# Will this change to a Trainium2 kernel pass its check?

The kernel runs 3 model parts in a row (w2v, aftf, olmo1) on the 8 cores of one Trainium2 chip. It is written with Tile and Bass and kept as a source tree under src/, which a build step joins into one file. The check builds it, runs it in the instruction-level simulator with the race detector on, and compares the outputs with a reference. The source before the change passes.

## The change

~~~diff
--- a/src/olmo1/plan.py
+++ b/src/olmo1/plan.py
@@ -1,7 +1,7 @@
 from src.common.types import BF16, F32
 KB = 1024
 AT = {"gate00": 0, "gate01": 8, "up00": 46, "up01": 54, "gate10": 16, "gate11": 86, "up10": 8, "up11": 54}
-SPAN = {"gate00": (3, 15), "up00": (3, 15), "gate01": (3, 6), "up01": (3, 6), "gate10": (13, 16), "up10": (8, 16), "gate11": (13, 16), "up11": (8, 16)}
+SPAN = {"gate00": (3, 15), "up00": (2, 15), "gate01": (3, 6), "up01": (2, 6), "gate10": (13, 16), "up10": (8, 16), "gate11": (13, 16), "up11": (8, 16)}
 DOWN = {"dn00": (70, 13), "dn01": (78, 13), "dn10": (165, 16), "dn11": (26, 16)}
 PLAN = {
     **{n: (o * KB, (128, 8, 512), BF16, *SPAN[n]) for n, o in AT.items()},
--- a/src/schedule.py
+++ b/src/schedule.py
@@ -29,23 +29,23 @@
     load.entered(K)
     consts.make(K)
     qkv.zeros(K)
-    load_(K, "late_rows", load.late_rows(K) + aftf_load.rows(K))
+    load_(K, "late_rows", load.late_rows(K) + load.project(K) + aftf_load.rows(K))
     K.read_rank()
-    with exchange.round_of(K, 5, "h0_1", "mixA_d", "hA_d", "pA_d0", "pA_d1"):
+    with exchange.round_of(K, 6, "h0_1", "mixA_d", "mixB_d", "hA_d", "pA_d0", "pA_d1"):
         w2v_enter.rows_first(K)
         gather(K, "h0_1", "h0_s")
         both = attend.Attend(K, (w2v.A, w2v.B))
-        rest = qkv.Rest(K, load.project(K) + load.kept(K) + load.after(K) + load.up(K) + load.down(K) + olmo1_load.vectors(K))
+        rest = qkv.Rest(K, load.kept(K) + load.up(K) + load.down(K) + olmo1_load.gate_up(K, "up00", "up01") + load.after(K) + olmo1_load.vectors(K))
         attend.steps(K, both, 12, rest, head=lambda s: w2v_enter.tiles(K, s))
-        scatter(K, "mixA_d", "mixA_s", later=True)()
-        attend.steps(K, both, 5, rest, kept=attend.FLIPS, loads=olmo1_load.gate_up(K, "up00", "up01"))
+        scatter(K, "mixA_d", "mixA_s")
+        attend.steps(K, both, 4, rest)
         project.matmuls(K, A, olmo1_load.gate_up(K, "gate00", "gate01"))
         project.statistics(K, A)
         aftf_load.columns(K)
         project.norm(K, A)
         project.columns(K, A)
-        gather(K, "hA_d", "hA_s", later=True)()
-        attend.steps(K, both, 7)
+        gather(K, "hA_d", "hA_s")
+        attend.steps(K, both, 6)
         project.bias(K, A)
         tables.load(K, ACTF.Gelu_apprx_tanh)
         olmo1_load.cast(K)
@@ -59,8 +59,8 @@
         attend.steps(K, both, 4)
         near.weigh(K)
         pA()
-    with exchange.round_of(K, 6, "mixB_d", "x1_d", "hB_d", "mix2_d", "h2_d0", "h2_d1"):
         scatter(K, "mixB_d", "mixB_s")
+    with exchange.round_of(K, 5, "x1_d", "hB_d", "mix2_d", "h2_d0", "h2_d1"):
         finish.run(K, A, ("stg2", 0), aftf_load.late(K)[:1])
         near.flip(K)
         enter.run(K, a["yA"])
--- a/src/w2v/attend.py
+++ b/src/w2v/attend.py
@@ -12,7 +12,7 @@
         yield q - g.spans[b][0], q // 256, q % 256 // 32, (stop - q) // 32
         q = stop
 FLIPS = (4, 6)
-BREAK = 4
+BREAK = 2
 class Attend:
     def __init__(self, K, groups):
         self.K, self.s, self.i = K, None, 0
--- a/src/w2v/plan.py
+++ b/src/w2v/plan.py
@@ -52,7 +52,7 @@
     "bd1": (68 * KB, (96, 1024), BF16, 0, 13),
     "st1": (62 * KB + 512, (128, 6, 16), F32, 0, 1),
     "stg1": (197 * KB + 768, (128, 2, 16), F32, 4, 13),
-    "att1": (63 * KB, (128, 24, 4), F32, 2, 6),
+    "att1": (63 * KB, (128, 22, 4), F32, 2, 6),
     "zg": (64 * KB, (96, 1024), BF16, 4, 7),
 }
 
--- a/src/w2v/qkv.py
+++ b/src/w2v/qkv.py
@@ -38,9 +38,9 @@
 def parity(cols, odd):
     return cols.rearrange("p (i two) -> p i two", two=2)[:, :, odd]
 class Rest:
-    CHUNKS = {2: (2, 1), 3: (2, 1), 4: (2, 1), 5: (2, 1), 12: (3, 0), 13: (0, 1), 14: (0, 1), 15: (0, 1)}
-    WARM = {0: 3, 1: 7, 6: 2, 7: 2, 9: 2, 10: 3, 13: 2, 14: 2, 15: 2, 16: 5}
-    NEEDS = (5, 11, 12)
+    CHUNKS = {2: (2, 1), 3: (2, 1), 4: (2, 1), 5: (2, 1), 8: (1, 1), 9: (1, 0), 12: (0, 1), 13: (0, 1), 14: (0, 1)}
+    WARM = {0: 3, 1: 7, 6: 2, 7: 2, 12: 2, 13: 2, 14: 2, 15: 2}
+    NEEDS = (5, 10, 11, 15)
     def __init__(self, K, loads):
         self.K, self.h0, self.h1, self.marks, self.loads = K, K.A["h0_0"], K.A["h0_1"], [], loads
         self.free = {5: [], 7: []}
~~~

## Review

The diff moves attend steps, loads and exchange rounds in src/schedule.py. This look, from the first hunk there, asks in what order loads, attend steps and scatters stand around the two exchange rounds.

~~~text
$ cat -n src/schedule.py | sed -n '1,80p'
1	from src.aftf import enter, mix, near
2	from src.aftf import groups as aftf_groups
3	from src.aftf import load as aftf_load
4	from src.aftf import plan as aftf_plan
5	from src.common import arena, consts, exchange, finish, mlp, project, stores, tables
6	from src.common.context import Kernel
7	from src.common.types import ACTF
8	from src.olmo1 import down, gateup
9	from src.olmo1 import enter as olmo1_enter
10	from src.olmo1 import fold as olmo1_fold
11	from src.olmo1 import load as olmo1_load
12	from src.olmo1 import plan as olmo1_plan
13	from src.w2v import attend, load, qkv
14	from src.w2v import enter as w2v_enter
15	from src.w2v import config as w2v
16	from src.w2v import plan as w2v_plan
17	from src.w2v.groups import GROUP
18	PLAN = {**consts.PLAN, **w2v_plan.PLAN, **aftf_plan.PLAN, **olmo1_plan.PLAN}
19	def run(tc, ins, outs):
20	    nc = tc.nc
21	    with nc.sbuf_tensor("arena", [128, arena.SIZE // 4], arena.F32) as slab:
22	        K = Kernel(tc, ins, outs, arena.Arena(nc, slab, PLAN))
23	        with tc.manual_schedule():
24	            stages(K)
25	def stages(K):
26	    a, load_ = K.A, K.stream.issue
27	    A, B, (C, D), P = GROUP["A"], GROUP["B"], aftf_groups.STRIPES, aftf_groups.PROJECT
28	    load_(K, "first", load.first(K))
29	    load.entered(K)
30	    consts.make(K)
31	    qkv.zeros(K)
32	    load_(K, "late_rows", load.late_rows(K) + aftf_load.rows(K))
33	    K.read_rank()
34	    with exchange.round_of(K, 5, "h0_1", "mixA_d", "hA_d", "pA_d0", "pA_d1"):
35	        w2v_enter.rows_first(K)
36	        gather(K, "h0_1", "h0_s")
37	        both = attend.Attend(K, (w2v.A, w2v.B))
38	        rest = qkv.Rest(K, load.project(K) + load.kept(K) + load.after(K) + load.up(K) + load.down(K) + olmo1_load.vectors(K))
39	        attend.steps(K, both, 12, rest, head=lambda s: w2v_enter.tiles(K, s))
40	        scatter(K, "mixA_d", "mixA_s", later=True)()
41	        attend.steps(K, both, 5, rest, kept=attend.FLIPS, loads=olmo1_load.gate_up(K, "up00", "up01"))
42	        project.matmuls(K, A, olmo1_load.gate_up(K, "gate00", "gate01"))
43	        project.statistics(K, A)
44	        aftf_load.columns(K)
45	        project.norm(K, A)
46	        project.columns(K, A)
47	        gather(K, "hA_d", "hA_s", later=True)()
48	        attend.steps(K, both, 7)
49	        project.bias(K, A)
50	        tables.load(K, ACTF.Gelu_apprx_tanh)
51	        olmo1_load.cast(K)
52	        fold = olmo1_fold.Fold(K, 0)
53	        olmo1_fold.steps(K, fold)
54	        mlp.run(K, A, range(4), loads=aftf_load.positions(K) + aftf_load.early(K) + aftf_load.after(K) + aftf_load.up(K) + aftf_load.down(K))
55	        mlp.run(K, A, downs=range(4), dve=False)
56	        scatter(K, "pA_d0", "pA_s0")
57	        mlp.run(K, A, downs=range(4, 8), dve=False)
58	        pA = scatter(K, "pA_d1", "pA_s1", later=True)
59	        attend.steps(K, both, 4)
60	        near.weigh(K)
61	        pA()
62	    with exchange.round_of(K, 6, "mixB_d", "x1_d", "hB_d", "mix2_d", "h2_d0", "h2_d1"):
63	        scatter(K, "mixB_d", "mixB_s")
64	        finish.run(K, A, ("stg2", 0), aftf_load.late(K)[:1])
65	        near.flip(K)
66	        enter.run(K, a["yA"])
67	        project.columns(K, aftf_groups.ENTER)
68	        x1 = gather(K, "x1_d", "x1_s", later=True)
69	        project.matmuls(K, B)
70	        project.statistics(K, B)
71	        project.norm(K, B)
72	        project.columns(K, B)
73	        x1()
74	        gather(K, "hB_d", "hB_s")
75	        project.bias(K, B)
76	        mix.run(K, aftf_load.late(K)[1:])
77	        scatter(K, "mix2_d", "mix2_s")
78	        mlp.run(K, B, (0, 1))
79	        project.matmuls(K, P, olmo1_load.gate_up(K, "up11", "up10"))
80	        project.statistics(K, P)
~~~

The order is shown: the old attend calls take 12, 5, 7 and 4 steps, 28 together; the new ones take 12, 4, 6 and 4, 26 together. Hazards opened: steps left over, the 22-row att1, lost kept and loads arguments. From the hunk on BREAK this look asks how steps and rows are used.

~~~text
$ cat -n src/w2v/attend.py | sed -n '1,75p'
1	from src.common.section import section
2	from src.common.types import ACTF, ALU, AX
3	from src.w2v.config import BLOCK
4	from src.w2v.load import BV
5	def units(g, b):
6	    q0, n = g.spans[b]
7	    return [(g, b, e, q0 + 128 * i, 128 * i) for i in range(n // 128) for e in range(2)] + [(g, b, None, q0 + n - 64, n - 64)]
8	def pieces(g, b):
9	    q, end = g.spans[b][0], sum(g.spans[b])
10	    while q < end:
11	        stop = min(end, (q // 256 + 1) * 256)
12	        yield q - g.spans[b][0], q // 256, q % 256 // 32, (stop - q) // 32
13	        q = stop
14	FLIPS = (4, 6)
15	BREAK = 4
16	class Attend:
17	    def __init__(self, K, groups):
18	        self.K, self.s, self.i = K, None, 0
19	        first, second = ([u for b in range(2) for u in units(g, b)] for g in groups)
20	        self.todo = first + [None] * BREAK + second
21	        self.exps, self.scaled, self.flipped, self.copied, self.mixed = [], [], [], [], []
22	    def into(self, s):
23	        self.s = s
24	    def ends(self, i):
25	        if not 0 <= i < len(self.todo) or not self.todo[i]:
26	            return False
27	        after = self.todo[i + 1] if i + 1 < len(self.todo) else None
28	        return not after or after[:2] != self.todo[i][:2]
29	    def at(self, i):
30	        return self.todo[i] if 0 <= i < len(self.todo) else None
31	    def step(self, rest=None):
32	        K, s, i, n = self.K, self.s, self.i, len(self.todo)
33	        if self.at(i - 4):
34	            self.copied.append(copy(K, s, self.todo[i - 4], i - 4, *self.flipped[i - 4]))
35	        elif 0 <= i - 4 < n:
36	            self.copied.append(self.copied[-1])
37	        if rest:
38	            rest.go(s, i, 0)
39	        if self.at(i):
40	            self.exps.append(weigh(K, s, self.todo[i], i, self.exps[-2:-1], [m for m, _ in self.flipped[i - 4 : i - 3]]))
41	        elif i < n:
42	            self.exps.append(self.exps[-1])
43	        if rest:
44	            rest.go(s, i, 1)
45	        if self.at(i - 3):
46	            self.flipped.append(flip(K, s, i - 3, FLIPS[(i - 3) % 2], self.scaled[i - 3], self.copied[-2:-1]))
47	        elif 0 <= i - 3 < n:
48	            self.flipped.append((self.flipped[-1][0], FLIPS[(i - 3) % 2]))
49	        if rest:
50	            rest.go(s, i, 2)
51	        if self.at(i - 1):
52	            self.scaled.append(scale(K, s, i - 1, self.exps[i - 1]))
53	        elif 0 <= i - 1 < n:
54	            self.scaled.append(self.scaled[-1])
55	        if self.ends(i - 4):
56	            self.mixed.append(mix(K, s, *self.todo[i - 4][:2], self.copied[-2:], self.mixed[-1:]))
57	        self.i += 1
58	def weigh(K, s, unit, i, pair_free, p_free):
59	    nc, a = K.nc, K.A
60	    g, b, e, q0, _ = unit
61	    q, pair, p, att = a["q" + g.name], a.pair[i % 2], a[f"p{i % 4}"], a["att1"]
62	    st = att[:, i, :]
63	    s.pe.wait(*pair_free)
64	    for half in range(2):
65	        c = BLOCK * b + 320 * half
66	        for e1 in (0, 1) if e is None else (e,):
67	            rows, kT = slice(64 * e1, 64 * e1 + 64), a[f"kT{e1}"]
68	            out, cols = (pair[rows, half, 0:320], slice(q0, q0 + 64)) if e is None else (pair[:, half, 0:320], slice(q0, q0 + 128))
69	            step = nc.tensor.matmul(out, lhsT=q[:, cols], rhs=kT[:, c : c + 320], start=True, stop=True)
70	    s.dve.wait(s.pe.tick(step))
71	    top = s.dve.tick(nc.vector.tensor_reduce(out=st[:, 0:1], in_=pair[:, :, 0:320], axis=AX.XY, op=ALU.max, negate=True))
72	    s.act.wait(top, *p_free)
73	    out = p[:, :].rearrange("p (h c) -> p h c", h=2)
74	    s.last(s.pe, q, a["kT0"], a["kT1"])
75	    s.last(s.act, pair, att, p)
~~~

The diff of src/schedule.py shows qkv.Rest receiving a reordered list of loads with olmo1_load.gate_up inside. From the hunk on CHUNKS, WARM and NEEDS, this look asks whether the new tables still cover each chunk of queries, keys and values.

~~~text
$ cat -n src/w2v/qkv.py | sed -n '1,80p'
1	from src.common import warm
2	from src.common.types import ACTF, ALU
3	from src.w2v.config import BLOCK
4	from src.w2v.load import BK, BQ
5	def features(K, ps, w, cols):
6	    for k in range(8):
7	        step = K.nc.tensor.matmul(ps, lhsT=K.A[w][:, k, :], rhs=cols(k), start=k == 0, stop=k == 7)
8	    return step
9	def values(K, ps, cols):
10	    for k in range(8):
11	        step = K.nc.tensor.matmul(ps, lhsT=cols(k), rhs=K.A["wv1"][:, k, :], start=k == 0, stop=k == 7)
12	    return step
13	def zeros(K):
14	    for e in range(2):
15	        K.nc.gpsimd.memset(K.A[f"kT{e}"][64 - 64 * e : 128 - 64 * e, :], 0.0)
16	def keys(K, s, clock, c, n, ps, full):
17	    nc = K.nc
18	    clock.wait(full)
19	    for e in range(2):
20	        kT, rows = K.A[f"kT{e}"], slice(64 * e, 64 * e + 64)
21	        out, bias = kT[rows, c : c + n], K.A["vec0"][rows, BK : BK + 1]
22	        if clock is s.act:
23	            step = nc.scalar.activation(out=out, in_=ps[rows, :], func=ACTF.Identity, bias=bias)
24	        else:
25	            step = nc.vector.tensor_scalar(out=out, in0=ps[rows, :], scalar1=bias, scalar2=None, op0=ALU.add)
26	        s.last(clock, kT, K.A["vec0"])
27	    return clock.tick(step)
28	def queries(K, s, g, c, n, ps, full):
29	    q, b = K.A["q" + g], K.A["vec0"][:, BQ : BQ + 1]
30	    s.dve.wait(full)
31	    s.last(s.dve, q, K.A["vec0"])
32	    return s.dve.tick(K.nc.vector.tensor_scalar(out=q[:, c : c + n], in0=ps, scalar1=b, scalar2=0.125, op0=ALU.add, op1=ALU.mult))
33	def valued(K, s, clock, t, n, ps, full):
34	    clock.wait(full)
35	    s.last(clock, K.A["v"])
36	    copy = K.nc.scalar.copy if clock is s.act else K.nc.vector.tensor_copy
37	    return clock.tick(copy(K.A["v"][:, t : t + n, :], ps.rearrange("p (t f) -> p t f", f=128)))
38	def parity(cols, odd):
39	    return cols.rearrange("p (i two) -> p i two", two=2)[:, :, odd]
40	class Rest:
41	    CHUNKS = {2: (2, 1), 3: (2, 1), 4: (2, 1), 5: (2, 1), 12: (3, 0), 13: (0, 1), 14: (0, 1), 15: (0, 1)}
42	    WARM = {0: 3, 1: 7, 6: 2, 7: 2, 9: 2, 10: 3, 13: 2, 14: 2, 15: 2, 16: 5}
43	    NEEDS = (5, 11, 12)
44	    def __init__(self, K, loads):
45	        self.K, self.h0, self.h1, self.marks, self.loads = K, K.A["h0_0"], K.A["h0_1"], [], loads
46	        self.free = {5: [], 7: []}
47	        self.pieces = self.all()
48	    def go(self, s, i, place):
49	        K, self.s = self.K, s
50	        n = self.CHUNKS.get(i, (0, 0))[place] if place < 2 else 0
51	        for _ in range(n):
52	            next(self.pieces)
53	        if not place and i in self.NEEDS:
54	            s.pe.wait(*self.marks)
55	        if place == 2 and i in self.WARM:
56	            bank = 7 if 5 < i < 12 else 5
57	            s.pe.wait(*self.free[bank])
58	            warm.matmuls(K, K.A.bank(bank), self.WARM[i])
59	            s.last(s.pe, K.A["ident"], K.A.pair[bank // 2])
60	    def project(self, bank, cols, w, tokens, by, block=1):
61	        ps = self.K.A.bank(bank)[:, cols]
62	        self.s.pe.wait(*self.free[bank])
63	        for k in range(8):
64	            step = self.K.nc.tensor.matmul(ps, lhsT=self.K.A[w][:, k, :], rhs=tokens(k), start=k == 0, stop=k == 7)
65	            if k < 7 and k % by == by - 1:
66	                yield
67	        self.full = self.s.pe.tick(step)
68	        self.s.last(self.s.pe, self.K.A[w], self.K.A[f"h0_{block}"])
69	    def ready(self, bank, mark):
70	        self.free[bank] = [mark]
71	        self.s.last(mark[0], self.K.A.pair[bank // 2])
72	        self.marks.append(mark)
73	    def all(self):
74	        K, h0, h1 = self.K, self.h0, self.h1
75	        first, rest = (lambda k: h1[:, :, 80 * k : 80 * k + 64]), (lambda k: h1[:, :, 80 * k + 64 : 80 * k + 80])
76	        five, seven = K.A.bank(5), K.A.bank(7)
77	        yield from self.project(7, slice(0, 512), "wk1", first, 2)
78	        K.stream.put(K, self.s, self.loads, self.full)
79	        self.ready(7, keys(K, self.s, self.s.act, BLOCK, 512, seven, self.full))
80	        yield
~~~

The earlier look showed one att1 row per entry of todo, BREAK empty entries between groups, and CHUNKS driving one generator, with the whole list of marks awaited at NEEDS and a bank's free marks before PE uses that bank again. This look reads on in Rest.all and asks which pieces fall at which new step, and which readers could meet unmarked writes.

~~~text
$ cat -n src/w2v/qkv.py | sed -n '73,135p'
73	    def all(self):
74	        K, h0, h1 = self.K, self.h0, self.h1
75	        first, rest = (lambda k: h1[:, :, 80 * k : 80 * k + 64]), (lambda k: h1[:, :, 80 * k + 64 : 80 * k + 80])
76	        five, seven = K.A.bank(5), K.A.bank(7)
77	        yield from self.project(7, slice(0, 512), "wk1", first, 2)
78	        K.stream.put(K, self.s, self.loads, self.full)
79	        self.ready(7, keys(K, self.s, self.s.act, BLOCK, 512, seven, self.full))
80	        yield
81	        yield from self.project(5, slice(0, 128), "wk1", rest, 8)
82	        yield
83	        yield from self.project(5, slice(128, 320), "wq1", lambda k: self.some(k, 1), 8)
84	        keys(K, self.s, self.s.dve, BLOCK + 512, 128, five[:, 0:128], self.full)
85	        self.ready(5, queries(K, self.s, "A", 320, 192, five[:, 128:320], self.full))
86	        yield
87	        yield from self.project(7, slice(0, 512), "wv1", first, 2)
88	        self.transposed(7, seven, 0, 512)
89	        yield
90	        yield from self.project(5, slice(0, 128), "wv1", rest, 8)
91	        self.transposed(5, five[:, 0:128], 512, 128)
92	        yield
93	        s, vT, ps = self.s, K.A["vT"], K.A.half(7)[:, 0:640]
94	        s.pe.wait(*self.free[5], *self.free[7])
95	        for t in range(5):
96	            step = K.nc.tensor.transpose(ps[:, 128 * t : 128 * t + 128], vT[:, 128 * t : 128 * t + 128], K.A["ident"][:, :])
97	        s.last(s.pe, vT, K.A["ident"])
98	        s.last(s.act, vT)
99	        self.ready(7, valued(K, s, s.act, 5, 5, ps, s.pe.tick(step)))
100	        yield
101	        yield from self.project(7, slice(0, 320), "wq1", lambda k: parity(h0[:, k, :], 0), 3, block=0)
102	        self.ready(7, queries(K, self.s, "B", 0, 320, seven[:, 0:320], self.full))
103	        yield
104	        yield from self.project(7, slice(0, 192), "wq1", lambda k: self.some(k, 0), 8)
105	        yield
106	        yield from self.project(7, slice(192, 320), "wq1", lambda k: h1[:, 6:8, 80 * k : 80 * k + 64], 8)
107	        yield
108	        yield from self.project(7, slice(320, 448), "wq1", rest, 8)
109	        self.ready(7, queries(K, self.s, "B", 320, 448, seven[:, 0:448], self.full))
110	        yield
111	    def some(self, k, odd):
112	        return self.h1[:, 0:6, 80 * k : 80 * k + 64].rearrange("p r (i two) -> p r i two", two=2)[:, :, :, odd]
113	    def transposed(self, bank, ps, c, n):
114	        self.s.act.wait(self.full)
115	        self.ready(bank, self.s.act.tick(self.K.nc.scalar.copy(self.K.A["vT"][:, c : c + n], ps)))
~~~

From attend.py the functions units and pieces take spans of each group, and weigh reads q, kT0 and kT1 by them. This look asks what spans and BLOCK are, so that steps, columns and the length of todo can be counted.

~~~text
$ cat -n src/w2v/config.py | sed -n '1,40p'
1	from dataclasses import dataclass
2	from concourse import bass
3	D, HEADS, HD, HID = 1024, 16, 64, 4096
4	BLOCK, BLOCKS, TOKENS = 640, 2, 1280
5	EPS = 1e-5
6	@dataclass(frozen=True)
7	class Group:
8	    name: str
9	    stripes: tuple
10	    spans: tuple
11	    @property
12	    def tokens(self):
13	        return 256 * len(self.stripes)
14	    @property
15	    def mine(self):
16	        return 32 * len(self.stripes)
17	A = Group("A", ((1, 2), (513, 2)), ((0, 320), (320, 192)))
18	B = Group("B", ((0, 2), (512, 2), (1024, 1)), ((0, 320), (320, 448)))
19	def rows(ap, first, step, start, n):
20	    if step == 1:
21	        return ap[bass.ds(start + first, n), :]
22	    return ap.rearrange("(n two) d -> n two d", two=2)[bass.ds(start + first // 2, n), first % 2, :]
~~~

The look at src/w2v/attend.py stopped inside weigh at line 75, and its function steps takes head, kept and loads in src/schedule.py. This look reads the rest of the file and asks how sections open and which banks flip, copy and mix touch.

~~~text
$ cat -n src/w2v/attend.py | sed -n '76,150p'
76	    return s.act.tick(nc.scalar.activation(out=out, in_=pair[:, :, 0:320], func=ACTF.Exp, bias=st[:, 0:1], scale=1.0, accum_out=st[:, 1:2]))
77	def scale(K, s, i, ready):
78	    nc, p, att = K.nc, K.A[f"p{i % 4}"], K.A["att1"]
79	    st = att[:, i, :]
80	    s.dve.wait(ready)
81	    s.dve.wait(s.dve.tick(nc.vector.reciprocal(st[:, 2:3], st[:, 1:2])))
82	    s.last(s.dve, p, att)
83	    return s.dve.tick(nc.vector.tensor_scalar(out=p[:, :], in0=p[:, :], scalar1=st[:, 2:3], scalar2=None, op0=ALU.mult))
84	def flip(K, s, i, bank, ready, bank_free):
85	    nc, p, ps = K.nc, K.A[f"p{i % 4}"], K.A.half(bank)
86	    s.pe.wait(ready, *bank_free)
87	    for r in range(5):
88	        step = nc.tensor.transpose(ps[:, 128 * r : 128 * r + 128], p[:, 128 * r : 128 * r + 128], K.A["ident"][:, :])
89	    s.last(s.pe, p, K.A["ident"], K.A.pair[bank // 2])
90	    return s.pe.tick(step), bank
91	def copy(K, s, unit, i, ready, bank):
92	    nc, a = K.nc, K.A
93	    _, b, e, _, c = unit
94	    cols = a.half(bank)[:, 0:640].rearrange("p (r t) -> p r t", r=5)
95	    clock, put = (s.dve, nc.vector.tensor_copy) if i % 4 == 3 else (s.act, nc.scalar.copy)
96	    clock.wait(ready)
97	    for e1 in (0, 1) if e is None else (e,):
98	        pT, n = a[f"pT{2 * b + e1}"], 64 if e is None else 128
99	        step = put(pT[:, :, c : c + n], cols[:, :, 64 * e1 : 64 * e1 + 64] if e is None else cols)
100	        s.last(clock, pT, a.pair[bank // 2])
101	    return clock.tick(step)
102	def mix(K, s, g, b, ready, bank_free):
103	    nc, a, n = K.nc, K.A, g.spans[b][1]
104	    out, mixed = a.bank(5)[:, 0:n], a[f"mix{g.name}_s"]
105	    s.pe.wait(*ready, *bank_free)
106	    for r in range(5):
107	        for e in range(2):
108	            rows, pT = slice(64 * e, 64 * e + 64), a[f"pT{2 * b + e}"]
109	            step = nc.tensor.matmul(out[rows, :], lhsT=a["v"][:, 5 * b + r, rows], rhs=pT[:, r, 0:n], start=r == 0, stop=r == 4)
110	            s.last(s.pe, pT, a["v"])
111	    s.dve.wait(s.pe.tick(step))
112	    for c, h, s0, ns in pieces(g, b):
113	        dst, src = mixed[:, s0 : s0 + ns, 32 * h : 32 * h + 32], out[:, c : c + 32 * ns].rearrange("p (s i) -> p s i", i=32)
114	        step = nc.vector.tensor_scalar(out=dst, in0=src, scalar1=a["vec1"][:, BV : BV + 1], scalar2=None, op0=ALU.add)
115	    s.last(s.dve, mixed, a["vec1"], a.pair[2])
116	    return s.dve.tick(step)
117	def steps(K, attend, n, rest=None, kept=FLIPS[:1], head=None, loads=()):
118	    with section(K, f"attend{attend.i}") as s:
119	        if head:
120	            head(s)
121	        attend.into(s)
122	        for i in range(n):
123	            attend.step(rest)
124	            if i == 0:
125	                K.stream.put(K, s, loads, (s.pe, s.pe.n))
126	    assert len(attend.copied) == len(attend.flipped) or attend.flipped[-1][1] in kept, "the transposes of a paused unit would be lost"
~~~

Group A holds 5 and 3 units, B 5 and 7, so todo is 8+2+12=22: att1 fits and 26 steps finish. Lines 77 to 110 yield 18 pieces; steps 8 and 9 finish B's first queries before NEEDS 10, 12 to 14 the rest before 15. Open: bank 4 at the pause, warm matmuls in bank 5 at step 12, earlier up00. From the plan hunk: what occupies 46 to 62 KB?

~~~text
$ cat -n src/w2v/plan.py | sed -n '1,60p'
1	from src.common.types import BF16, F32
2	KB = 1024
3	PLAN = {
4	    **{f"xt{t}": ((46 + 2 * t) * KB, (128, 1024), BF16, 0, 0) for t in range(5)},
5	    "xe1": (56 * KB, (80, 1024), BF16, 0, 0),
6	    "sq": (147 * KB + 512, (128, 4, 1024), BF16, 0, 0),
7	    "h0_s": (58 * KB, (128, 8, 80), BF16, 0, 1),
8	    "h0_0": (0, (128, 8, 640), BF16, 0, 2),
9	    "h0_1": (10 * KB, (128, 8, 640), BF16, 0, 2),
10	    "wq1": (121 * KB, (128, 8, 128), BF16, 0, 2),
11	    "wk1": (123 * KB, (128, 8, 128), BF16, 0, 2),
12	    "wv1": (125 * KB, (128, 8, 128), BF16, 0, 2),
13	    "vT": (190 * KB, (128, 640), BF16, 1, 2),
14	    "qA": (135 * KB, (128, 512), BF16, 0, 6),
15	    "qB": (136 * KB, (128, 768), BF16, 0, 6),
16	    "kT0": (137 * KB + 512, (128, 1280), BF16, 0, 5),
17	    "kT1": (159 * KB, (128, 1280), BF16, 0, 5),
18	    "v": (140 * KB, (128, 10, 128), BF16, 0, 6),
19	    "p0": (142 * KB + 512, (128, 640), BF16, 2, 6),
20	    "p1": (142 * KB + 1792, (128, 640), BF16, 2, 6),
21	    "p2": (142 * KB + 3072, (128, 640), BF16, 2, 6),
22	    "p3": (142 * KB + 4352, (128, 640), BF16, 2, 6),
23	    **{f"pT{i}": ((181 * KB, 147 * KB + 512)[i // 2] + 4480 * (i % 2), (128, 5, 448), BF16, 2, 6) for i in range(4)},
24	    "wo1": (70 * KB, (128, 8, 1024), BF16, 0, 7),
25	    "wup1": (86 * KB, (128, 8, 512), BF16, 0, 9),
26	    "wdn1": (94 * KB, (128, 4, 1024), BF16, 0, 11),
27	    "xA": (102 * KB, (64, 1024), F32, 0, 8),
28	    "xB": (106 * KB, (96, 1024), F32, 0, 13),
29	    "xAb": (110 * KB, (64, 1024), BF16, 0, 5),
30	    "xBb": (195 * KB, (96, 1024), BF16, 0, 9),
31	    "mixA_s": (114 * KB, (128, 8, 64), BF16, 2, 4),
32	    "mixA_d": (115 * KB, (128, 8, 64), BF16, 0, 4),
33	    "mixB_s": (116 * KB, (128, 8, 96), BF16, 3, 7),
34	    "mixB_d": (117 * KB + 512, (128, 8, 96), BF16, 0, 7),
35	    "hA_s": (121 * KB, (128, 8, 64), BF16, 4, 6),
36	    "hB_s": (122 * KB, (128, 8, 96), BF16, 7, 9),
37	    "hA_d": (127 * KB, (128, 8, 512), BF16, 0, 6),
38	    "hB_d": (143 * KB, (128, 8, 768), BF16, 7, 9),
39	    "hidA": (159 * KB, (128, 4, 512), BF16, 6, 6),
40	    "hidB": (159 * KB, (128, 4, 768), BF16, 9, 11),
41	    **{f"pA_s{h}": (165 * KB + 4096 * h, (128, 8, 256), BF16, 6, 8) for h in range(2)},
42	    **{f"pA_d{h}": (173 * KB + 4096 * h, (128, 8, 256), BF16, 0, 8) for h in range(2)},
43	    **{f"pB_s{h}": (181 * KB + 6144 * h, (128, 8, 384), BF16, 11, 13) for h in range(2)},
44	    **{f"pB_d{h}": (143 * KB + 6144 * h, (128, 8, 384), BF16, 11, 13) for h in range(2)},
45	    "yA": (193 * KB, (64, 1024), BF16, 8, 10),
46	    "yB": (195 * KB, (96, 1024), BF16, 13, 14),
47	    "rows0": (22 * KB, (1, 2304), BF16, 0, 0),
48	    "rows1": (27 * KB, (1, 2688), BF16, 0, 1),
49	    "vec0": (198 * KB + 576, (128, 18), F32, 0, 2),
50	    "vec1": (197 * KB, (128, 40), F32, 0, 13),
51	    "bo1": (66 * KB, (1, 1024), BF16, 0, 7),
52	    "bd1": (68 * KB, (96, 1024), BF16, 0, 13),
53	    "st1": (62 * KB + 512, (128, 6, 16), F32, 0, 1),
54	    "stg1": (197 * KB + 768, (128, 2, 16), F32, 4, 13),
55	    "att1": (63 * KB, (128, 24, 4), F32, 2, 6),
56	    "zg": (64 * KB, (96, 1024), BF16, 4, 7),
57	}
~~~

Copy index 11 runs on DVE (11 % 4 is 3) while the mix after index 14 awaits copies 13 and 14 on ACT; copy 11 runs at step 15, before the pause, and flip 13 at step 16, after it. From the pause of bank 4 in front of project.matmuls, this look asks which banks src/common/project.py names.

~~~text
$ grep -rnE 'def |bank|pair|half|section|put|wait|last' src/common/project.py
2:from src.common.section import section
4:def matmuls(K, p, loads=()):
7:    with section(K, "project_" + p.x) as s:
8:        for half, bank in enumerate(p.halves):
9:            ps, cols = a.bank(bank)[0:T, :], slice(512 * half, 512 * half + 512)
12:                s.last(s.pe, a["ones"], a[p.bias_row])
15:                if half == r == 0:
16:                    K.stream.put(K, s, loads, s.pe.tick(mm))
17:            s.free(s.pe.tick(mm), a.pair[bank // 2])
18:        s.last(s.pe, mix, w)
19:def statistics(K, p):
22:    with section(K, "stats_" + p.x) as s:
23:        for half, bank in enumerate(p.halves):
24:            ps, cols = a.bank(bank), slice(512 * half, 512 * half + 512)
25:            s.dve.wait(s.dve.tick(nc.vector.tensor_tensor(out=x[:, cols], in0=xb[:, cols], in1=ps[0:T, :], op=ALU.add)))
26:            s.last(s.dve, a.pair[bank // 2])
27:            ready = s.dve.tick(nc.vector.bn_stats(out=sc[:, 2 + 6 * half : 8 + 6 * half], in_=x[:, cols]))
29:        s.last(s.dve, x, xb)
30:        s.last(s.pool, a["power"], a[p.scratch])
31:def norm(K, p):
34:    with section(K, "norm_" + p.x) as s:
36:        s.last(s.dve, x, z, a[p.scratch])
37:def bias(K, p):
39:    with section(K, "bias_" + p.x) as s:
41:        s.last(s.pool, x, after)
42:def columns(K, p):
45:    with section(K, "columns_" + p.h) as s:
46:        for half, clock in enumerate((s.dve, s.act)):
47:            ps, chunks = a.half(p.banks[half]), (range(5), range(5, 8))[half]
51:            clock.wait(s.pe.tick(step))
55:                if half:
60:            s.last(clock, h, vec, a.pair[p.banks[half] // 2])
61:        s.last(s.pe, z, a["ident"])
~~~

The first hunk also moves mixB_d into the first round and drops later=True from scatter and gather. This look, from exchange.round_of and scatter in src/schedule.py, asks how rounds, counts and waits are built in the exchange file.

~~~text
$ grep -rnE '[a-z]' src/common/exchange.py
1:from contextlib import contextmanager
2:from concourse import mybir
3:from concourse.replica_groups import get_cc_xor_peer_info
4:from src.common.section import whole
5:from src.common.types import CORES, GROUPS
6:@contextmanager
7:def round_of(K, transfers, *filled):
8:    outs = [whole(K.A[n]) for n in filled]
9:    with K.tc.collective(replica_groups=GROUPS, shared_outs=outs, sems=transfers) as cc:
10:        K.round = (cc, iter(cc.sems))
11:        yield
12:        assert next(K.round[1], None) is None, "the round has transfers left"
13:def send(K, dst, src, later, **how):
14:    cc, sems = K.round
15:    arrived = next(sems)
16:    with K.nc.named_scope("send_" + src.tensor.name):
17:        inc = cc.remote_dma_broadcast_einops(dst, src, remote_sem=arrived, **how)
18:        if later:
19:            return lambda: cc.wait_inc(arrived, inc, acquire=[dst], block_collective=True)
20:        cc.wait_inc(arrived, inc, acquire=[dst])
21:def gather(K, dst, src, later=False):
22:    flat = src if len(src.shape) == 2 else src.rearrange("p k t -> p (k t)")
23:    return send(K, dst, flat, later, repeat="R p c -> S p R c")
24:def scatter(K, dst, src, later=False):
25:    return send(K, dst, src, later, rearrange="R p S c -> S p R c")
26:def to_root(K, dst, parts, queue):
27:    cc, sems = K.round
28:    arrived = next(sems)
29:    for place, src in parts(0):
30:        queue.dma_start(out=place, in_=src)
31:    for arm in K.tc.SwitchCoreId([mybir.EngineType.Pool], n=128):
32:        rank = arm.logical % CORES
33:        if rank:
34:            peer = get_cc_xor_peer_info(arm.logical, rank)
35:            for place, src in parts(rank):
36:                cc.remote_dma(place, src, remote_sem=arrived, pid=peer.peer_pid, routing_id=peer.peer_routing_id, dma_engine_mask=peer.peer_dma_mask)
37:        else:
38:            masks = [get_cc_xor_peer_info(arm.logical + r, r).peer_dma_mask for r in range(1, CORES)]
39:            cc.wait_entry_barrier(synchronizes=[whole(dst)])
40:            cc.wait_inc(arrived, len(parts(0)) * sum(m.bit_count() for m in masks), acquire=[whole(dst)])
~~~

src/w2v/plan.py shows 46 to 62 KB held by xt, xe1 and h0_s up to stage 1, so stage 2 is free there among its tiles. Project's banks are fields: halves and banks. The four-step call pauses with unit 12 flipped into bank 4. Which banks do the group definitions give, and which other plan lines lie in 46 to 62 KB?

~~~text
$ grep -rnE 'halves *[=:]|banks *[=:]|GROUP = |GROUP\[|Projec|bank\([0-9]|half\([0-9]|[( ](4[4-9]|5[0-9]|6[01]) ?(\*|\+|,)|def (gate_up|project|after|kept|up|down|vectors|late_rows|rows)\(' src
src/olmo1/down.py:8:            ps = a.bank(2 * half + ch % 2)
src/olmo1/down.py:21:    ps = a.half(6)[:, 0:256]
src/olmo1/down.py:34:        ps = a.bank(4)[:, 0 : 32 * tiles]
src/olmo1/down.py:43:            rows = a.half(6 + n0 // 8)[0:32, 0 : 128 * min(8, tiles - n0)]
src/olmo1/plan.py:3:AT = {"gate00": 0, "gate01": 8, "up00": 46, "up01": 54, "gate10": 16, "gate11": 86, "up10": 8, "up11": 54}
src/olmo1/enter.py:19:            ps = a.half(4 + half)
src/olmo1/load.py:1:def vectors(K):
src/olmo1/load.py:6:def gate_up(K, *names):
src/olmo1/load.py:13:def down(K, *names):
src/schedule.py:27:    A, B, (C, D), P = GROUP["A"], GROUP["B"], aftf_groups.STRIPES, aftf_groups.PROJECT
src/common/warm.py:9:        s.pe.tick(matmuls(K, K.A.bank(7), n))
src/common/mlp.py:12:        return self.K.A.bank(6 + (self.i - 1) % 2)[:, 0:n]
src/common/mlp.py:16:def up(K, s, p, banks, tiles):
src/common/mlp.py:31:def down(K, s, p, banks, tiles, dve=True):
src/common/mlp.py:50:        banks = Banks(K, s)
src/common/finish.py:18:            ps, cols = a.half(2 + h)[rows, 0:512], slice(512 * h, 512 * h + 512)
src/aftf/mix.py:5:def project(K, s, bank, w, bias_row=None):
src/aftf/mix.py:42:        he = flip(K, s, a.half(3)[:, 0:512], heT, heN, heavy, s.dve, nc.vector.tensor_copy)
src/aftf/mix.py:43:        hv = flip(K, s, a.half(0)[:, 0:512], hvT, hvN, both, s.act, nc.scalar.copy)
src/aftf/mix.py:45:        part = s.dve.tick(nc.vector.reciprocal(rden[:, :], a.bank(4)))
src/aftf/mix.py:55:            step = nc.vector.tensor_tensor(out=dst[:, h], in0=two(rden), in1=two(a.bank(5)), op=ALU.mult)
src/aftf/groups.py:3:ENTER = SimpleNamespace(T=MINE, at=0, z="zg2", h="x1_s", vec="vec2", gain=GA, bias=BA, banks=(4, 5))
src/aftf/groups.py:4:PROJECT = SimpleNamespace(T=MINE, mix="mix2_d", w="wo2", bias_row=None, halves=(0, 2), xb="xC", x="xC", z="zg2", scratch="stg2", row=1, eps=EPS, after="bd2")
src/aftf/groups.py:7:        T=32, at=32 * h, z="zg2", h=f"h2_s{h}", vec="vec2", gain=GM, bias=BM, banks=((4, 5), (0, 2))[h], hd=f"h2_d{h}", wup="wup2", hid=f"hid2_{h}", bup=BUP,
src/aftf/near.py:24:            ps = a.half(6 + r % 2)
src/aftf/load.py:7:def rows(K):
src/aftf/load.py:12:        ps, c = a.bank(5)[:, 0:39], ROW["b_k"]
src/aftf/load.py:18:def after(K):
src/aftf/load.py:24:def up(K):
src/aftf/load.py:26:def down(K):
src/w2v/config.py:19:def rows(ap, first, step, start, n):
src/w2v/groups.py:7:        T=g.mine, mix=f"mix{n}_d", w="wo1", bias_row="bo1", halves=((0, 2), (6, 7))["AB".index(n)], xb=f"x{n}b", x="x" + n, z="zg", h=f"h{n}_s", scratch="stg1", row="AB".index(n), vec="vec1", gain=GM, bias=BM, eps=EPS,
src/w2v/groups.py:8:        after="bd1", banks=banks, hd=f"h{n}_d", wup="wup1", hid="hid" + n, bup=BUP, wdn="wdn1", ps=f"p{n}_s", pd=f"p{n}_d", y="y" + n, at=0,
src/w2v/groups.py:10:GROUP = {"A": names(A, (5, 7)), "B": names(B, (4, 5))}
src/w2v/plan.py:4:    **{f"xt{t}": ((46 + 2 * t) * KB, (128, 1024), BF16, 0, 0) for t in range(5)},
src/w2v/plan.py:5:    "xe1": (56 * KB, (80, 1024), BF16, 0, 0),
src/w2v/plan.py:7:    "h0_s": (58 * KB, (128, 8, 80), BF16, 0, 1),
src/w2v/enter.py:12:        early, late = a.bank(7)[:, 0:18], a.bank(6)[:, 0:21]
src/w2v/enter.py:13:        warm.matmuls(K, a.bank(5), 6)
src/w2v/enter.py:26:        warm.matmuls(K, a.bank(5), 4)
(59 lines in all)
~~~

Project A uses banks 0 and 2, its columns 5 and 7, so unit 12 in bank 4 survives that pause; no plan line printed puts another tile at 46 to 62 KB in stage 2. Dropping later=True drops block_collective in exchange.send line 19. What do the libraries do with that argument?

~~~text
$ grep -rnE 'block_collective|def collective\(|def wait_inc\(|shared_outs' lib/concourse
(library or docs, not printed)
~~~

Open: warm matmuls in bank 5 at step 12 after the mix of step 11, and up00 and up01 in stage 2. From section, last, put and Arena, named in the files read, this look asks what Arena asserts and how section opens.

~~~text
$ grep -rnE 'def (section|last|free|put|issue|enter|take|tick|wait|whole|__getattr__|__getitem__|matmuls|open|close)\(|critical|tile_critical|SPAN|stage|release|acquire|slot|overlap|assert|class (Arena|Stream|Section)|add_dep|dma_start' src/common
src/common/warm.py:2:def matmuls(K, ps, n):
src/common/section.py:3:def whole(t):
src/common/section.py:8:    def tick(self, step):
src/common/section.py:12:    def wait(self, *marks):
src/common/section.py:17:class Section:
src/common/section.py:23:    def free(self, mark, *tensors):
src/common/section.py:25:    def last(self, clock, *tensors):
src/common/section.py:28:    def close(self):
src/common/section.py:35:def section(K, name):
src/common/section.py:37:    with K.nc.named_scope(name), K.tc.tile_critical(name=name, done=done):
src/common/arena.py:13:        assert hi <= SIZE and lo % 32 == 0, f"{n} ends at {hi}"
src/common/arena.py:15:            assert hi <= lo2 or hi2 <= lo or b < a2 or b2 < a, f"{n} and {n2} share bytes in stages {max(a, a2)}..{min(b, b2)}"
src/common/arena.py:16:class Arena:
src/common/arena.py:24:    def __getitem__(self, name):
src/common/stream.py:3:class Stream:
src/common/stream.py:7:    def put(self, K, s, loads, *marks):
src/common/stream.py:15:            K.nc.sync.dma_start(out=dst, in_=src, allow_slow_non_contiguous=bool(slow)).then_inc(sem, 16)
src/common/stream.py:18:    def issue(self, K, name, loads):
src/common/mlp.py:9:    def take(self, n):
src/common/project.py:4:def matmuls(K, p, loads=()):
src/common/exchange.py:12:        assert next(K.round[1], None) is None, "the round has transfers left"
src/common/exchange.py:19:            return lambda: cc.wait_inc(arrived, inc, acquire=[dst], block_collective=True)
src/common/exchange.py:20:        cc.wait_inc(arrived, inc, acquire=[dst])
src/common/exchange.py:30:        queue.dma_start(out=place, in_=src)
src/common/exchange.py:40:            cc.wait_inc(arrived, len(parts(0)) * sum(m.bit_count() for m in masks), acquire=[whole(dst)])
src/common/stores.py:12:            K.nc.sync.dma_start(out=dst, in_=src)
~~~

The grep in lib/ pointed to tile.py lines 734 to 806 and open_sends.py line 656: for a semaphore that is not a kept one, wait_inc without block_collective is announced for data dependences and executes nothing itself. The second grep showed Arena assertions on bytes per stage and tile_critical sections, not their bodies. Open stay reuse of h0_s by up01 and the mixB_d round exit. Does the check pass?

## Verdict

1. The change starts group B two steps earlier, loads up00 and up01 in stage 2, and moves mixB_d into the first round.
2. Rows: config.py 17-18 give 8 and 12 units; with BREAK 2 todo is 22, so att1 fits, and 12+4+6+4=26 steps reach the last copy and mix.
3. Queries: qkv.py 77-110 yields 18 times. Steps 2-5 take 12, steps 8-9 three, steps 12-14 three. NEEDS 10 and 15 wait before weigh 10 and 15 read qB.
4. Copy 11 is on DVE, while mix after 14 awaits 13 and 14 on ACT; copy 11 runs at step 15, in the attend call before that mix. Copy 19 is covered by flip 21.
5. Pauses after steps 11, 15 and 21 satisfy kept=(4,). Project A uses banks 0 and 2, its columns 5 and 7, so unit 12 in bank 4 survives.
6. Warm matmuls in bank 5 at step 12 follow mix 11, whose DVE read is declared at line 115; a section boundary likely orders them. Bank 7 has no warm matmuls between steps 8 and 9.
7. Bytes 46-62 KB hold w2v tiles until stage 1. Open: up01 overwrites h0_s soon after its send; PE's mark at line 78 proves arrivals, and Tile likely tracks the source read.
8. Transfers: six names, six sends; then five names. Open: without block_collective the wait_inc calls for mixA_d, hA_d and mixB_d execute nothing themselves. The h0_s reuse weighs most; it likely holds.

Forecast: passes.

## The check

~~~text
tile_stack_w2v_aftf_olmo1.py: 39 modules, 1457 lines
Relative error of output 0 in the simulator: 3.680e-03
Relative error of output 1 in the simulator: 4.888e-03
Relative error of output 2 in the simulator: 5.939e-03
1 passed
~~~

## What the pass rests on

The changed kernel passed with three relative errors under 6e-3, which does not show why. Of the hazards traced, the wait at step 15 is new, since group B's second block now starts at index 15. Without 15 in NEEDS, does anything else hold PE from reading columns 320 to 767 of qB too early?

NEEDS 15 makes PE wait for the DVE mark of the queries in columns 320 to 767 of qB, written at step 14 within piece 18, before weigh 15 reads them as lhsT. Without it PE at step 15 waits for exps[13] on ACT, which depends on DVE work older than that write; flip 11 waits for scaled[11], older too. The matmul of unit 15 then has no order against the DVE write of qB, and the race detector should report the pair.

~~~diff
--- a/src/w2v/qkv.py
+++ b/src/w2v/qkv.py
@@ -40,7 +40,7 @@
 class Rest:
     CHUNKS = {2: (2, 1), 3: (2, 1), 4: (2, 1), 5: (2, 1), 8: (1, 1), 9: (1, 0), 12: (0, 1), 13: (0, 1), 14: (0, 1)}
     WARM = {0: 3, 1: 7, 6: 2, 7: 2, 12: 2, 13: 2, 14: 2, 15: 2}
-    NEEDS = (5, 10, 11, 15)
+    NEEDS = (5, 10, 11)
     def __init__(self, K, loads):
         self.K, self.h0, self.h1, self.marks, self.loads = K, K.A["h0_0"], K.A["h0_1"], [], loads
         self.free = {5: [], 7: []}
~~~

Data race: the race detector should report a RaceCondition on qB between the DVE tensor_scalar of the queries, columns 320 to 767, and a PE matmul of unit 15 in section attend12.

~~~text
tile_stack_w2v_aftf_olmo1.py: 39 modules, 1457 lines
E   concourse.bass_interp.WorkerFailure: Worker process crashed during simulation: 1 (exit code 1), 2 (exit code 1), 3 (exit code 1), 4 (exit code 1), 5 (exit code 1), 6 (exit code 1), 7 (exit code 1), 8 (exit code 1)
E   Worker 1 raised RuntimeError: Attempt to read data for sbuf tensor timed_kernel/qB_114 (id: 27) accessed memory that's uninitialized [len(self.mem_ids) = 154]
E   caused by RuntimeError: in instruction I-1093: OpDebugInfo(OpDebugInfoData { op_name: None, tensorizer_id: None, filename: Some("tile_stack_w2v_aftf_olmo1.py"), lineno: Some(920), bass_funcname: Some("w2v_attend__weigh"), kernel_name: Some("test_tile_stack_w2v_aftf_olmo1:timed_kernel/attend12"), 
E   (The other workers' errors are in this exception's `raised`, and on stderr.)
1 failed
~~~

## Why

In src/w2v/qkv.py DVE writes the last queries of group B, columns 320 to 767 of qB, at step 14. Unit 15, the first of B's second block, reads the first 128 of these columns in weigh at step 15, in the same attend call, and NEEDS 15 puts PE's wait for the marks before that read. With 15 taken out, the run failed in weigh, section attend12, on uninitialized qB memory. The runs do not isolate the earlier loads of up00 and up01 or the move of mixB_d. The try's forecast slipped in naming a RaceCondition: the check of what a read finds reported it. In these runs the kernel held where PE's first read of B's last queries followed a wait on their marks or stood in a later attend call than their write, and failed with neither.

Read before the verdict: src/schedule.py:1-80, src/w2v/attend.py:1-75, src/w2v/qkv.py:1-80, src/w2v/qkv.py:73-135, src/w2v/config.py:1-40, src/w2v/attend.py:76-150, src/w2v/plan.py:1-60.
